# Will this change to a Trainium2 kernel pass its check?

The kernel runs 3 model parts in a row (gemma, jetmoe, whisper) on the 8 cores of one Trainium2 chip. It is written with Tile and Bass and kept as a source tree under src/, which a build step joins into one file. The check builds it, runs it in the instruction-level simulator with the race detector on, and compares the outputs with a reference. The source before the change passes.

## The change

~~~diff
--- a/src/whisper/order.py
+++ b/src/whisper/order.py
@@ -17,7 +17,7 @@
 from src.whisper.plan import core_registers, remote_tiles
 from src.whisper.project import co_projection, o_projection, residual, residual_columns
 from src.whisper.self_attn import (
-    evacuate_qk, evacuate_v, gather_mixC, gather_mixO, ln1_moments, ln1_normalize, ln1_transpose, project_qkv, self_mix,
+    evacuate_qk, evacuate_v, gather_mixC, gather_mixO, ln1_normalize, ln1_transpose, project_qkv, self_mix,
     self_mix_transpose, self_scores, self_softmax, self_transposes, self_transposes_c, swap_c,
 )
 from src.whisper.vectors import constants, feature_columns, late_constants, more_constants, qkv_bias, row_tables
@@ -46,6 +46,8 @@
     k.background.settle()
     yield
     k.ex.settle()
+    k.background.run("T10 T11 T20 K10 K11")
+    k.background.settle()
 def connect(k, handed):
     (x,) = handed.columns(D)
     k.x = x[0:T, :]
@@ -53,9 +55,6 @@
     load_next(k)
 def self_attention(k):
     run, warm = k.background.run, partial(keep_warm, k)
-    ln1_moments(k)
-    run("T10 T11 T20 K10 K11", load=False)
-    k.background.settle()
     ln1_normalize(k)
     ln1_transpose(k)
     warm(4, 4)
--- a/src/whisper/self_attn.py
+++ b/src/whisper/self_attn.py
@@ -5,12 +5,11 @@
 from src.common.norms import row_moments, rsqrt_by_log
 from src.common.softmax import divide, exponentials, row_maximum
 from src.whisper.config import CW, D, NK, SCALE, T
-def ln1_moments(k):
+def ln1_normalize(k):
+    nc = k.nc
     st = k.tile("work", "ln1_st", [T, 3, 6], F32)
-    k.ln1_mv = k.tile("work", "ln1_mv", [T, 2], F32)
-    row_moments(k.nc, k.ln1_mv[:], st[:], k.x)
-def ln1_normalize(k):
-    nc, mv = k.nc, k.ln1_mv
+    mv = k.tile("work", "ln1_mv", [T, 2], F32)
+    row_moments(nc, mv[:], st[:], k.x)
     rstd = k.tile("work", "ln1_rstd", [T, 1], F32)
     rsqrt_by_log(nc, rstd[:], mv[:, 1:2], eps=k.eps[:T])
     k.xn = k.tile("early", "xn", [T, D])
~~~

## Review

The change moves the background run of T10 T11 T20 K10 K11 and a settle from self_attention into the function before connect, and merges ln1_moments into ln1_normalize. This read is to find out what src/whisper/order.py holds around those places and which function the moved lines join.

~~~text
$ cat -n src/whisper/order.py | sed -n '1,80p'
1	from functools import partial
2	from src.common.arena import Space
3	from src.common.base import F32
4	from src.common.exchange import Exchange
5	from src.common.matmul import keep_warm, make_zeros
6	from src.common.plan import KV_BANKS_BESIDE_SCORES, WHISPER, WHISPER_BANKS
7	from src.common.program import Layer
8	from src.common.steps import Background
9	from src.whisper.config import D, T
10	from src.whisper.cross_attn import (
11	    cross_mix, cross_norm, cross_out, cross_scores, cross_softmax, cross_spread, cross_transpose, gather_cmix,
12	)
13	from src.whisper.cross_kv import conflicts, kv_units, swap_k, swap_v
14	from src.whisper.cross_query import cross_q, cross_q_tiles, cross_qc_tile, fold_cq, spread_cq, swap_cq
15	from src.whisper.loads import late_weights, load_early, load_frames, load_next
16	from src.whisper.mlp import exchange_partials, final_residual, fold_up, gather_output, mlp, reduce_columns
17	from src.whisper.plan import core_registers, remote_tiles
18	from src.whisper.project import co_projection, o_projection, residual, residual_columns
19	from src.whisper.self_attn import (
20	    evacuate_qk, evacuate_v, gather_mixC, gather_mixO, ln1_moments, ln1_normalize, ln1_transpose, project_qkv, self_mix,
21	    self_mix_transpose, self_scores, self_softmax, self_transposes, self_transposes_c, swap_c,
22	)
23	from src.whisper.vectors import constants, feature_columns, late_constants, more_constants, qkv_bias, row_tables
24	class Whisper(Layer):
25	    def __init__(self, program):
26	        super().__init__(program, "whisper", Space(program.arena, "whisper", WHISPER, WHISPER_BANKS))
27	        self.mark = {}
28	        self.oT = None
29	def prepare(k):
30	    k.remote = remote_tiles(k)
31	    load_early(k)
32	    rows_sent = yield
33	    load_frames(k, rows_sent)
34	    k.nc.scalar.preload_act_table_set("natural_log_exp_and_others")
35	    make_zeros(k, "first")
36	    keep_warm(k, 9, 7)
37	    core_registers(k)
38	    constants(k)
39	    k.background = Background(k, kv_units(k), conflicts)
40	    k.lnA, out = feature_columns(k, k.rowsA, "early", "lnA", "columns", F32)
41	    out()
42	    qkv_bias(k)
43	    k.ex = Exchange(k.net, [tile[:] for tile in k.remote], sends=20, lanes=1, tally=True)
44	    k.ex.everyone(k.hello[:], k.second[:], repeat="R p q -> S (R p) q")
45	    k.background.run("T00 T01 k_bias K00a K01a K00b K01b")
46	    k.background.settle()
47	    yield
48	    k.ex.settle()
49	def connect(k, handed):
50	    (x,) = handed.columns(D)
51	    k.x = x[0:T, :]
52	    k.nc.scalar.preload_act_table_set("natural_log_exp_and_others")
53	    load_next(k)
54	def self_attention(k):
55	    run, warm = k.background.run, partial(keep_warm, k)
56	    ln1_moments(k)
57	    run("T10 T11 T20 K10 K11", load=False)
58	    k.background.settle()
59	    ln1_normalize(k)
60	    ln1_transpose(k)
61	    warm(4, 4)
62	    out = residual_columns(k)
63	    project_qkv(k, 0)
64	    project_qkv(k, 1)
65	    out()
66	    more_constants(k)
67	    evacuate_qk(k)
68	    swap_c(k)
69	    project_qkv(k, 2)
70	    self_transposes(k)
71	    run("M0 T21")
72	    self_scores(k, 0)
73	    self_scores(k, 1)
74	    evacuate_v(k)
75	    run("T30 K20 K21 T31")
76	    warm(1, 0)
77	    self_softmax(k, 0)
78	    self_softmax(k, 1)
79	    self_mix_transpose(k, (0, 1))
80	    warm(1, 0)
~~~

The lines showed that prepare is a generator: after its last yield it runs k.ex.settle(), the place where the moved run and settle go, and that the run of T10 to K11 loses load=False. This read is to find out what Background.run, its load argument and settle do.

~~~text
$ cat -n src/common/steps.py | sed -n '1,80p'
1	def run(steps, count=None):
2	    while count is None or count > 0:
3	        try:
4	            next(steps)
5	        except StopIteration:
6	            return
7	        if count is not None:
8	            count -= 1
9	def play(*steps):
10	    for step in steps:
11	        if callable(step):
12	            step()
13	        elif isinstance(step, tuple):
14	            run(*step)
15	        else:
16	            run(step)
17	class Background:
18	    def __init__(self, k, units, conflicts):
19	        self.k, self.units, self.conflicts = k, units, conflicts
20	        self.copy_out, self.pending, self.loads = None, "", []
21	    def run(self, names, load=True):
22	        for name in names.split():
23	            assert not (self.pending and self.conflicts(self.pending, name)), (self.pending, name)
24	            copy_out = self.units.pop(name)()
25	            self.settle()
26	            self.copy_out, self.pending = copy_out, name
27	            if self.loads and load:
28	                self.loads.pop(0)(self.k.last)
29	    def settle(self):
30	        if self.copy_out:
31	            self.copy_out()
32	        self.copy_out, self.pending = None, ""
33	    def load_rest(self, instruction):
34	        while self.loads:
35	            self.loads.pop(0)(instruction)
~~~

Background.run builds a unit, settles the unit before it, and with load=True pops one entry of self.loads if the list holds any; the list starts empty; settle calls the pending copy_out. This read is to find out what units T10, T11, T20, K10 and K11 read, write and allocate, and what conflicts forbids.

~~~text
$ cat -n src/whisper/cross_kv.py | sed -n '1,80p'
1	from src.common.base import ALU, BF16, F32, P, ts
2	from src.common.evacuate import copy, shifted
3	from src.common.matmul import accumulate, turn
4	from src.common.plan import KV_BANKS
5	from src.whisper.config import HF, NF, NK
6	from src.whisper.vectors import vector_units
7	ON_ACT = (1, 2)
8	def conflicts(pending, name):
9	    return pending[0] == "T" and name[0] != "T" and pending[1] == name[1]
10	def kv_units(k):
11	    nc = k.nc
12	    k.space.lay(k, "memT", memT=[P, NK, HF])
13	    k.space.lay(k, "remote", kn=[P, 2 * HF], kco=[P, HF], vn=[P, NF, 320])
14	    k.space.lay(k, "remote", F32, b_ckf=[P, 3])
15	    k.kv_banks = list(KV_BANKS)
16	    def bank():
17	        k.kv_banks.append(k.kv_banks.pop(0))
18	        return k.kv_banks[-1]
19	    def frames(f):
20	        return slice(128 * f, 128 * f + 128)
21	    def transpose(f, half):
22	        def unit():
23	            pt = k.bank("memT", [P, 5, 128], BF16, turn=half)
24	            blocks = [k.mem[f][:, 5 * half + a :: NK] for a in range(5)]
25	            k.last = turn(nc, [pt[:, a, :] for a in range(5)], blocks, k.const.ident)
26	            dst = k.memT[:, 5 * half : 5 * half + 5, frames(f)]
27	            return lambda: copy(nc, "scalar" if half or f in ON_ACT else "vector", dst, pt[:])
28	        return unit
29	    def k_heads(f, n):
30	        cell = {}
31	        dst, bias = k.kn[:, HF * n + 128 * f : HF * n + 128 * f + 128], k.b_ckf[:, n : n + 1]
32	        cols = slice(192 * n, 192 * n + 128)
33	        def multiply(half):
34	            pairs = [(k.w_ck[half][:, a, cols], k.memT[:, 5 * half + a, frames(f)]) for a in range(5)]
35	            k.last = accumulate(nc, cell["ps"][:], pairs, start=half == 0, stop=half == 1)
36	        def first():
37	            cell["ps"] = k.bank(bank(), [P, 128])
38	            multiply(0)
39	        def second():
40	            multiply(1)
41	            return lambda: shifted(nc, "scalar" if n or f in ON_ACT else "vector", dst, cell["ps"][:], bias)
42	        def whole():
43	            first()
44	            return second()
45	        return first, second, whole
46	    def k_middle(f):
47	        def unit():
48	            ps = k.bank(bank(), [P, 128])
49	            for a in range(NK):
50	                for b in range(2):
51	                    nc.tensor.matmul(
52	                        ps[ts(b, 64), :], lhsT=k.w_ck[a // 5][:, a % 5, 128:192], rhs=k.memT[:, a, frames(f + b)],
53	                        start=a == 0, stop=a == NK - 1,
54	                    )
55	            def out():
56	                for b in range(2):
57	                    shifted(nc, "scalar", k.kco[0:64, frames(f + b)], ps[ts(b, 64), :], k.b_ckf[ts(b, 64), 2:3])
58	            return out
59	        return unit
60	    def v_frames(f):
61	        cell = {}
62	        def multiply(half):
63	            pairs = [(k.memT[:, 5 * half + a, frames(f)], k.w_cv[half][:, a, :]) for a in range(5)]
64	            k.last = accumulate(nc, cell["ps"][:], pairs, start=half == 0, stop=half == 1)
65	        def first():
66	            cell["ps"] = k.bank(bank(), [P, 320])
67	            multiply(0)
68	        def second():
69	            ps = cell["ps"]
70	            multiply(1)
71	            return lambda: nc.vector.tensor_tensor(out=k.vn[:, f, :], in0=ps[:], in1=k.b_cvb[:], op=ALU.add)
72	        return [first, second]
73	    k_bias, norms, own, v_bias = vector_units(k, bank)
74	    units = dict(k_bias=k_bias, norms=norms, own=own, v_bias=v_bias)
75	    for f in range(NF):
76	        v = v_frames(f)
77	        for n in range(2):
78	            units[f"T{f}{n}"] = transpose(f, n)
79	            for part, unit in zip(("a", "b", ""), k_heads(f, n)):
80	                units[f"K{f}{n}{part}"] = unit
~~~

The units use banks through k.bank and KV_BANKS. The filling of loads in Background is not yet seen. This grep is to find out who resumes prepare, what runs around it, and where the list loads is filled.

~~~text
$ grep -rnE 'prepare|connect\(|background|\.loads|handed|self_attention' src
src/jetmoe/dispatch.py:36:def slot_scales_prepare(k):
src/jetmoe/order.py:11:    evacuate_gathered, gather_tile, norm_scales, slot_scales, slot_scales_prepare, sum_squares, transpose_half,
src/jetmoe/order.py:15:from src.jetmoe.loads import keep_own_rows, load_routed, load_shared, load_small
src/jetmoe/order.py:36:def receive(k, handed):
src/jetmoe/order.py:37:    k.x = handed.columns(D)
src/jetmoe/order.py:74:def connect(k):
src/jetmoe/order.py:81:    slot_scales_prepare(k)
src/jetmoe/order.py:127:def handed(k):
src/whisper/order.py:15:from src.whisper.loads import late_weights, load_early, load_frames, load_next
src/whisper/order.py:29:def prepare(k):
src/whisper/order.py:39:    k.background = Background(k, kv_units(k), conflicts)
src/whisper/order.py:45:    k.background.run("T00 T01 k_bias K00a K01a K00b K01b")
src/whisper/order.py:46:    k.background.settle()
src/whisper/order.py:49:def connect(k, handed):
src/whisper/order.py:50:    (x,) = handed.columns(D)
src/whisper/order.py:54:def self_attention(k):
src/whisper/order.py:55:    run, warm = k.background.run, partial(keep_warm, k)
src/whisper/order.py:58:    k.background.settle()
src/whisper/order.py:94:    run = k.background.run
src/whisper/order.py:98:    k.background.settle()
src/whisper/order.py:99:    k.background.loads += k.stream.one_by_one(late_weights(k))
src/whisper/order.py:105:    k.background.run("V%d0 V%d1" % (f, f), load=load)
src/whisper/order.py:106:    k.background.settle()
src/whisper/order.py:109:    bg, run = k.background, k.background.run
src/whisper/order.py:152:    k.background.load_rest(k.mark["x2s"])
src/schedule.py:14:        whisper.self_attention(w)
src/schedule.py:16:        w.background.loads += jetmoe.stores(j)
src/schedule.py:27:    jetmoe.receive(j, gemma.handed(g))
src/schedule.py:42:    jetmoe.connect(j)
src/schedule.py:47:    head, tail = whisper.prepare(w), jetmoe.combine(j)
src/schedule.py:54:    whisper.connect(w, jetmoe.handed(j))
src/gemma/order.py:11:from src.gemma.loads import load_attention, load_columns, load_down, load_first_group, load_gate_up
src/gemma/order.py:175:def handed(k):
src/common/steps.py:20:        self.copy_out, self.pending, self.loads = None, "", []
src/common/steps.py:27:            if self.loads and load:
src/common/steps.py:28:                self.loads.pop(0)(self.k.last)
src/common/steps.py:34:        while self.loads:
src/common/steps.py:35:            self.loads.pop(0)(instruction)
~~~

The grep pointed to src/schedule.py line 47 as the place that drives whisper.prepare and jetmoe.combine; loads is filled at schedule.py line 16 and order.py line 99. This read is to find out where the last section of prepare runs relative to combine and connect.

~~~text
$ cat -n src/schedule.py | sed -n '1,70p'
1	from src.common.steps import run
2	from src.gemma import order as gemma
3	from src.jetmoe import order as jetmoe
4	from src.whisper import order as whisper
5	def run_layers(program):
6	    with program.tc.manual_schedule():
7	        g, j, w = gemma.Gemma(program), jetmoe.Jetmoe(program), whisper.Whisper(program)
8	        gemma.attention(g)
9	        gemma.first_group(g)
10	        gemma_to_jetmoe(g, j)
11	        jetmoe.before_routed(j)
12	        jetmoe.routed(j)
13	        jetmoe_to_whisper(j, w)
14	        whisper.self_attention(w)
15	        whisper.self_output(w)
16	        w.background.loads += jetmoe.stores(j)
17	        whisper.cross_attention(w)
18	        whisper.cross_mixing(w)
19	        whisper.cross_output(w)
20	def gemma_to_jetmoe(g, j):
21	    mlp, tail = gemma.other_groups(g), gemma.output(g, first=jetmoe.D)
22	    run(mlp, 1)
23	    jetmoe.begin(j)
24	    run(mlp)
25	    run(tail, 1)
26	    jetmoe.prefetch(j, after=g.hidden_sent)
27	    jetmoe.receive(j, gemma.handed(g))
28	    for t in range(3):
29	        run(tail, 1)
30	        if t == 0:
31	            jetmoe.load_routed(j, 1)
32	        jetmoe.route(j, t)
33	    gemma.store(g, 0)
34	    gemma.store(g, 1)
35	    run(tail, 1)
36	    jetmoe.tile_ahead(j, 0, between=lambda: run(tail, 1))
37	    jetmoe.tile_ahead(j, 1)
38	    run(tail, 1)
39	    jetmoe.load_routed(j, 2, after=g.last_finished)
40	    jetmoe.last_tiles(j)
41	    run(tail)
42	    jetmoe.connect(j)
43	    gemma.store(g, 2)
44	    gemma.store(g, 3)
45	    jetmoe.load_routed(j, 3)
46	def jetmoe_to_whisper(j, w):
47	    head, tail = whisper.prepare(w), jetmoe.combine(j)
48	    run(head, 1)
49	    run(tail, 1)
50	    head.send(j.rows_sent)
51	    run(tail)
52	    run(head)
53	    jetmoe.fallback(j)
54	    whisper.connect(w, jetmoe.handed(j))
~~~

The banks and regions are defined in src/common/plan.py, which src/whisper/order.py line 6 imports. This read is to find out the byte ranges and PSUM banks of the two layers that overlap in time.

~~~text
$ cat -n src/common/plan.py | sed -n '1,80p'
1	from src.common.arena import check_apart
2	CONST = (210688, 2304)
3	GEMMA = {
4	    "h2": (0, 18432),
5	    "hid0": (18432, 18432),
6	    "hid1": (36864, 18432),
7	    "hid2": (55296, 18432),
8	    "hid3": (73728, 18432),
9	    "wo": (92160, 9216),
10	    "wr": (101376, 9216),
11	    "w0": (110592, 24576),
12	    "w1": (135168, 24576),
13	    "w2": (159744, 24576),
14	    "keep": (184320, 26368),
15	}
16	GEMMA_Y = (162176, 18432)
17	JETMOE = {
18	    "ring": (0, 90112),
19	    "hs_all": (90112, 11264),
20	    "mine": (106496, 4096),
21	    "xT": (110592, 16384),
22	    "recv": (126976, 8192),
23	    "rows": (135168, 8064),
24	    "ws": (143232, 11264),
25	    "early": (154496, 5248),
26	    "x": (162176, 18432),
27	    "late": (180608, 3712),
28	    "keep": (184320, 23808),
29	    "next": (208128, 2560),
30	}
31	DENSE = {"w": (110592, 24576), "hid": (143232, 11264), "x": (188416, 19712)}
32	WHISPER = {
33	    "remote": (0, 32768),
34	    "first": (32768, 57344),
35	    "memT": (90112, 16384),
36	    "late": (106496, 28672),
37	    "early": (135168, 8064),
38	    "wide": (143232, 18944),
39	    "work": (180608, 27520),
40	    "x": (208128, 2560),
41	}
42	GEMMA_BANKS = {
43	    "xT": (0, 1, 6), "rot": 7, "k": 2, "v": 3, "q": (4, 5),
44	    "scores": 6, "turned": 1, "mix": 7,
45	    "gain": (7, 2), "y": (2, 3), "row_y": 1, "row_x": 1, "sum_y": 0, "sum_x": 6, "x1T": 0, "r2": 6,
46	    "w_gate": (4, 2), "w_up": (5, 3),
47	    "w_gate_piped": (0, 2, 4), "w_up_piped": (1, 3, 5),
48	    "y2": (6, 5), "row_z": (0, 0, 0, 1), "sum_z": (7, 7, 7, 0),
49	}
50	DOWN_BANKS = ((0, 3), (3, 3), (6, 3), (9, 3), (12, 2), (14, 2))
51	CUT_BANKS = ({"vector": 0, "scalar": 1}, {"vector": 2, "scalar": 3}, {"vector": 4}, {"scalar": 5})
52	TURN_BANKS = ((6, 7), (6, 7), (0, 1), (4, 5))
53	SUM_BANKS = ({"vector": 2, "scalar": 3}, {"vector": 6, "scalar": 7}, {"vector": 6}, {"scalar": 7})
54	WHISPER_BANKS = {
55	    "b_qkv": 2, "columns": 5,
56	    "x_own": 3, "hT": (7, 5), "qk": 6, "v": 7, "qk_turned": 5, "qkc_turned": 7,
57	    "self_scores": (6, 5, 7), "self_P": 6, "self_mix": 5,
58	    "project": (5, 6), "gram": 7,
59	    "memT": (0, 1),
60	    "cq_rows": 0, "cq_gb": 5, "cq": 7, "cq_turned": 7, "cqc": 5,
61	    "scores": (0, 3), "P": (0, 1, 3, 4), "norm": 0, "mix": 2, "mix_c": 5,
62	    "up_gb": 4, "x2_turned": 7, "up": (0, 1, 2, 3, 4), "ln3": 6, "down": (7, 5, 0), "reduce": 4,
63	}
64	KV_BANKS = [2, 3, 4]
65	KV_BANKS_BESIDE_SCORES = [6, 7]
66	check_apart([JETMOE[r] for r in ("ws", "early", "late")], [GEMMA[r] for r in ("hid0", "h2", "wo")])
67	check_apart([WHISPER[r] for r in ("first", "memT", "early")], [JETMOE[r] for r in ("mine", "recv", "ws", "keep")])
68	check_apart([WHISPER[r] for r in ("remote", "first", "memT", "early")], DENSE.values())
69	check_apart([JETMOE["x"], JETMOE["next"]], [*DENSE.values(), *(WHISPER[r] for r in WHISPER if r != "x")])
70	assert GEMMA_Y == JETMOE["x"] and JETMOE["next"] == WHISPER["x"]
~~~

The grep showed src/jetmoe/order.py line 127 as the handed function and line 47 of schedule.py names combine. This read is to find out what combine does before the last section of prepare runs.

~~~text
$ cat -n src/jetmoe/order.py | sed -n '70,140p'
70	        sum_squares(k, b)
71	    for h in range(2):
72	        transpose_half(k, 3, h, "vector")
73	    norm_scales(k, 1)
74	def connect(k):
75	    remote = [k.hs_all[:], k.sx[0:OWN, :], k.x_next[:], *(tile[:] for tile in k.y_recv)]
76	    k.ex = Exchange(k.net, remote, sends=3 + len(BATCHES) + 2, lanes=len(BATCHES) + 1)
77	def before_routed(k):
78	    shared_products(k, 0)
79	    hs = [shared_activate(k, 0)]
80	    shared_products(k, 1)
81	    slot_scales_prepare(k)
82	    slot_scales(k)
83	    hs.append(shared_activate(k, 1))
84	    evacuate_gathered(k, (ND - 1,))
85	    shared_products(k, 2)
86	    shared_turn(k, 0, hs[0])
87	    evacuate_gathered(k, range(0, 4))
88	    shared_turn(k, 1, hs[1])
89	    hs.append(shared_activate(k, 2))
90	    evacuate_gathered(k, range(4, BLOCKS_BEFORE))
91	    shared_products(k, 3)
92	    shared_turn(k, 2, hs[2])
93	def routed(k):
94	    p = k.pipe
95	    keep_own_rows(k)
96	    gate_section(k, p)
97	    sent = shared_gather_send(k)
98	    load_window_starts(k)
99	    up_start_section(k, p)
100	    for arrival in sent:
101	        k.ex.announce(arrival)
102	    up_section(k, p)
103	    down_section(k, p)
104	def combine(k):
105	    shared = shared_rows_exchange(k)
106	    rows = [send_rows(k, i) for i in range(len(BATCHES))]
107	    k.rows_sent = k.ex.last_send
108	    yield
109	    k.ex_root = Exchange(k.net, [k.y[:]], sends=len(BATCHES), lanes=len(BATCHES), stream="root")
110	    k.ex.announce(shared)
111	    for i, groups in enumerate(BATCHES):
112	        for g in groups:
113	            start_sums(k, g)
114	        k.ex.announce(rows[i])
115	        for g in groups:
116	            finish_sums(k, g)
117	            copy_sums(k, g)
118	        hand_on(k, i)
119	    for i in range(len(BATCHES)):
120	        collect(k, i)
121	    k.ex_root.root_arrived([k.y[:]])
122	    k.ex.settle()
123	def fallback(k):
124	    flag = k.nc.values_load(k.flag[:], min_val=0, max_val=N_CORES * E + E)
125	    with k.tc.If(flag > 0):
126	        recompute_dense(k)
127	def handed(k):
128	    return Handed([k.x_next[:]])
129	def stores(k):
130	    return [lambda _, b=b: store(k, b) for b in range(TB)]
~~~

The lines showed that the last section of prepare runs after combine and before jetmoe.fallback, so units T10 to K11 now stand ahead of a conditional block that recomputes. This grep is to find out where recompute_dense, k.bank, root_arrived and hand_on are defined.

~~~text
$ grep -rnE 'def (recompute_dense|bank|lay|tile|settle|root_arrived|hand_on|collect|turn|accumulate|copy|shifted|load|one_by_one|after|remote_tiles|check_apart|keep_warm|make_zeros|row_moments|columns|constants|qkv_bias|vector_units)\b' src
src/jetmoe/fallback.py:91:def recompute_dense(k):
src/jetmoe/combine.py:28:def hand_on(k, i):
src/jetmoe/combine.py:30:def collect(k, i):
src/whisper/cross_kv.py:16:    def bank():
src/whisper/plan.py:3:def remote_tiles(k):
src/whisper/vectors.py:7:def constants(k):
src/whisper/vectors.py:43:def qkv_bias(k):
src/whisper/vectors.py:57:def vector_units(k, bank):
src/common/evacuate.py:2:def copy(nc, engine, out, src):
src/common/evacuate.py:17:def shifted(nc, engine, out, src, bias):
src/common/handover.py:4:    def columns(self, n):
src/common/arena.py:9:def check_apart(one, other):
src/common/arena.py:19:    def bank(self, name, shape, dtype, bank):
src/common/arena.py:32:    def tile(self, region, name, shape, dtype=BF16, at=None):
src/common/arena.py:40:    def lay(self, owner, region, dtype=BF16, **shapes):
src/common/arena.py:50:    def bank(self, role, shape, dtype=F32, turn=0):
src/common/stream.py:62:    def load(self, name, loads, after=None, flight=SLOTS, **how):
src/common/stream.py:94:    def one_by_one(self, pieces):
src/common/steps.py:29:    def settle(self):
src/common/matmul.py:3:def accumulate(nc, out, pairs, start=True, stop=True, raises=None, **how):
src/common/matmul.py:20:def turn(nc, outs, blocks, ident, raises=None):
src/common/matmul.py:38:def make_zeros(k, region, columns=512):
src/common/matmul.py:41:def keep_warm(k, n, bank):
src/common/exchange.py:99:    def root_arrived(self, buffers):
src/common/exchange.py:110:    def settle(self):
src/common/norms.py:18:def row_moments(nc, out, partial, x, width=512):
src/build.py:158:def load(name):
~~~

The plan lines gave "memT" banks 0 and 1, KV_BANKS 2, 3 and 4, and DENSE ranges beside memT (90112 to 106496); the grep pointed to fallback.py line 91 for recompute_dense. This read is to find out which bytes and banks the conditional block uses.

~~~text
$ cat -n src/jetmoe/fallback.py | sed -n '1,80p'
1	from functools import partial
2	import concourse.bass as bass
3	from src.common.arena import Space
4	from src.common.base import ACTF, ALU, AX, BF16, F32, I32, N_CORES, P, ts
5	from src.common.constants import select
6	from src.common.evacuate import scaled
7	from src.common.exchange import gather_over_cores, sum_over_cores
8	from src.common.matmul import accumulate, turn
9	from src.common.norms import rsqrt_by_root, square_sum
10	from src.common.plan import DENSE
11	from src.jetmoe.config import CAP, D, E, EPS, N_BANKS, ND, NF, OWN, T, TB, WIN
12	def overflow_limits(k):
13	    pool, n = k.nc.gpsimd, N_CORES + 1
14	    k.groups = k.tile("keep", "groups", [P, n])
15	    pool.tensor_tensor(k.groups[:, 0:N_CORES], k.before[:, 1:n], k.before[:, 0:N_CORES], ALU.subtract)
16	    pool.memset(k.groups[:, N_CORES:n], 1.0)
17	    k.limit = k.tile("keep", "limit", [n, 1], F32)
18	    pool.memset(k.limit[:], float(WIN))
19	    select(pool, k.limit[:], ALU.not_equal, float(CAP), -N_CORES, 1, 0)
20	def overflow_counts(k):
21	    nc, n = k.nc, N_CORES + 1
22	    over = k.tile("keep", "over", [n, E + 1], F32)
23	    nc.vector.tensor_scalar(over[:, 0:E], k.routing["counts"], k.limit[:], None, ALU.is_gt)
24	    nc.vector.tensor_reduce(over[:, E : E + 1], over[:, 0:E], AX.X, ALU.add)
25	    k.over = k.tile("keep", "over16", [n, 1])
26	    nc.vector.tensor_copy(k.over[:], over[:, E : E + 1])
27	def overflow_flag(k):
28	    nc, n = k.nc, N_CORES + 1
29	    place = k.bank(4, [1, 1])
30	    nc.tensor.matmul(place[:], k.over[:], k.groups[0:n, N_CORES:n], start=True, stop=True)
31	    k.flag = k.tile("keep", "flag", [1, 1], I32)
32	    nc.vector.tensor_copy(k.flag[:], place[:])
33	class Scratch:
34	    def __init__(self, k):
35	        tile = Space(k.program.arena, "dense", DENSE, {}).tile
36	        self.w = tile("w", "w", [P, NF * 512])
37	        self.x, self.h, self.junk = (tile("x", n, [P, D]) for n in ("x", "h", "junk"))
38	        self.act = tile("x", "act", [P, 2 * P], F32)
39	        self.rows = [tile("x", f"rows{i}", [P, 512], F32) for i in range(2)]
40	        self.hid = tile("hid", "hid", [P, NF, P])
41	        self.hT = tile("hid", "hT", [P, ND, P])
42	        self.gates = tile("hid", "gates", [P, E])
43	        self.mine = tile("hid", "mine", [P, E], F32)
44	        self.ps = [k.bank(i, [P, 512]) for i in range(N_BANKS)]
45	        for n in ("weight", "ssq", "eps", "std", "rstd"):
46	            setattr(self, n, tile("hid", n, [P, 1], F32))
47	def gather_x(k):
48	    own, every = k.nc.dram_tensor("dense_own", [OWN, D], BF16), k.nc.dram_tensor("dense_x", [T, D], BF16)
49	    k.stream.aside(k.nc.gpsimd, [(own[:, :], k.sx[OWN:P, :])])
50	    gather_over_cores(k.tc, own[:, :], every[:, :])
51	    rows = every[:, :].rearrange("(p b) d -> p b d", b=TB)
52	    return lambda b: rows[:, bass.ds(b, 1), :].rearrange("p b d -> p (b d)")
53	def normalize(k, s, x_rows, tokens):
54	    nc, dve = k.nc, k.nc.vector
55	    k.stream.aside(nc.gpsimd, [(s.x[:], x_rows), (s.gates[:], k.ins["gates"][tokens, :])])
56	    dve.tensor_tensor(s.mine[:], s.gates[:], k.is_mine[:], ALU.mult)
57	    dve.tensor_reduce(s.weight[:], s.mine[:], AX.X, ALU.add)
58	    square_sum(nc, s.junk[:], s.x[:], s.ssq[:])
59	    dve.memset(s.eps[:], EPS)
60	    rsqrt_by_root(nc, s.rstd[:], s.std[:], s.ssq[:], 1.0 / D, s.eps[:])
61	    dve.tensor_scalar(s.h[:], s.x[:], s.rstd[:], None, ALU.mult)
62	    for j in range(ND):
63	        turned = s.ps[j % 2][:].bitcast(BF16)[:, 0:P]
64	        turn(nc, [turned], [s.h[:].rearrange("p (q j) -> p j q", j=ND)[:, j, :]], k.const.ident)
65	        scaled(nc, "vector", s.hT[:, j, :], turned, k.gT[:, j : j + 1])
66	def project(k, s):
67	    nc, n = k.nc, 2
68	    for f0 in range(0, NF, n):
69	        for m, name in enumerate(("w_gate", "w_up")):
70	            v = k.ins[name][:, :, :].rearrange("o (p j) f -> p (o j) f", p=P)
71	            w = s.w[:, ts(m, ND * n * P)].rearrange("p (j f) -> p j f", j=ND)
72	            k.stream.aside(nc.gpsimd, [(w, v[:, :, f0 * P : (f0 + n) * P])])
73	            for i in range(n):
74	                ps = s.ps[2 + 2 * m + i][:, 0:P]
75	                accumulate(nc, ps, [(w[:, j, ts(i, P)], s.hT[:, j, :]) for j in range(ND)])
76	                if m == 0:
77	                    nc.scalar.activation(s.act[:, ts(i, P)], ps, ACTF.Silu)
78	                else:
79	                    nc.vector.tensor_tensor(s.hid[:, f0 + i, :], ps, s.act[:, ts(i, P)], ALU.mult)
80	def project_down(k, s, part, tokens):
~~~

Hazards: memT or kn bytes against those of the fallback; the dense banks against the banks of T10 to K11; waits crossing the If. The grep put hand_on at combine.py line 28 and collect at line 30, both run before the last section of prepare. This read is to find out which banks and tiles those steps hold when T10 is built.

~~~text
$ cat -n src/jetmoe/combine.py | sed -n '1,80p'
1	from src.common.base import P, SP, ts
2	from src.common.evacuate import copy
3	from src.common.handover import spread_rows
4	from src.common.matmul import accumulate
5	from src.common.plan import SUM_BANKS
6	from src.jetmoe.config import batch_columns, BATCHES, GROUPS, in_batch, OWN, TB
7	def send_rows(k, i):
8	    pattern = "R (S r) u f -> S (R r) u f"
9	    return k.ex.scatter(k.y_recv[i][:], k.y_send[i][:], pattern, announce=False, lane=i > 0)
10	def sum_places(g):
11	    width, (_, at) = GROUPS[g][1] * P // len(SUM_BANKS[g]), in_batch(g)
12	    for n, (name, b) in enumerate(SUM_BANKS[g].items()):
13	        yield slice(at + n * width, at + (n + 1) * width), b, name
14	def start_sums(k, g):
15	    at = batch_columns(in_batch(g)[0]).start
16	    for cols, b, _ in sum_places(g):
17	        k.sums[b] = k.bank(b, [OWN, cols.stop - cols.start])
18	        sx = k.sx[:, at + cols.start : at + cols.stop]
19	        accumulate(k.nc, k.sums[b][:], [(k.pair[:], sx)], stop=False, skip_group_check=True)
20	def finish_sums(k, g):
21	    rows = k.y_recv[in_batch(g)[0]]
22	    for cols, b, _ in sum_places(g):
23	        pairs = [(k.weigh[:, u, :], rows[:, u, cols]) for u in range(2)]
24	        accumulate(k.nc, k.sums[b][:], pairs, start=False, skip_group_check=True)
25	def copy_sums(k, g):
26	    for cols, b, name in sum_places(g):
27	        copy(k.nc, name, k.mine[in_batch(g)[0]][:, cols], k.sums[b][:])
28	def hand_on(k, i):
29	    spread_rows(k.ex, k.x_next, k.mine[i][0 : OWN // TB, :], batch_columns(i))
30	def collect(k, i):
31	    cols, own = batch_columns(i), OWN // TB
32	    def pieces(rank):
33	        return [(k.y[ts(rank, own), b, cols], k.mine[i][ts(b, own), :]) for b in range(TB)]
34	    k.ex_root.root(pieces, [k.y[:]], settle=i == len(BATCHES) - 1, own=True, wait=False)
35	def store(k, b):
36	    for _, rank in k.net.peers.arms([SP]):
37	        if not rank:
38	            k.stream.store([(k.out[ts(b, P), :], k.y[:, b, :])])
~~~

Moved units also share k.kv_banks with k_bias. This read is to find out which bank k_bias takes and where k.b_ckf is written.

~~~text
$ cat -n src/whisper/vectors.py | sed -n '1,80p'
1	import concourse.bass as bass
2	from src.common.base import ALU, AX, BF16, F32, P
3	from src.common.constants import diagonal, select, up_to_diagonal
4	from src.common.evacuate import copy
5	from src.common.matmul import spread_row
6	from src.whisper.config import CW, EPS, NA, NB, NK, T, TC
7	def constants(k):
8	    nc = k.nc
9	    k.mask = k.tile("first", "mask", [T, T])
10	    up_to_diagonal(nc.gpsimd, k.mask[:])
11	    k.second = k.tile("first", "second", [1, 2])
12	    nc.vector.memset(k.second[:, 0:1], 0.0)
13	    nc.vector.memset(k.second[:, 1:2], 1.0)
14	    k.eps = k.tile("first", "eps", [P, 1], F32)
15	    nc.vector.memset(k.eps[:], EPS)
16	    k.space.lay(k, "first", QA=[P, 120], QB=[P, 120], QC=[P, 120])
17	    for t in (k.QA, k.QB, k.QC):
18	        nc.vector.memset(t[:], 0.0)
19	def more_constants(k):
20	    nc = k.nc
21	    k.every16 = k.tile("first", "every16", [P, 16])
22	    with nc.allow_low_precision("sums of one 1 and zeros"):
23	        nc.vector.tensor_reduce(
24	            out=k.every16[:], in_=k.const.ident[:].rearrange("p (r s) -> p s r", s=16), axis=AX.X, op=ALU.add
25	        )
26	def late_constants(k):
27	    for t in (k.kco, k.kcr):
28	        k.nc.gpsimd.memset(t[64:128, :], 0.0)
29	    k.mark["cleared"] = k.nc.gpsimd.memset(k.OUT[:], 0.0)
30	def row_tables(k):
31	    pool = k.nc.gpsimd
32	    k.space.lay(k, "first", sel=[120, 2, 128], tok=[120, 2, T], tokC=[120, TC])
33	    pool.memset(k.sel[:], 1.0)
34	    pool.memset(k.tok[:], 0.0)
35	    pool.memset(k.tokC[:], 0.0)
36	    for j, n in enumerate((NA, NB)):
37	        select(pool, k.sel[:, j, 0:64], ALU.is_ge, 0.0, n - 1, -1, 0)
38	        select(pool, k.sel[:, j, 64:128], ALU.is_ge, 0.0, -n, 1, 0)
39	        cols = k.tok[:, j, 0:NA] if j == 0 else k.tok[:, j, NA:T]
40	        diagonal(pool, cols)
41	        diagonal(pool, cols, n)
42	    diagonal(pool, k.tokC[:], 2 * NB)
43	def qkv_bias(k):
44	    ps = k.bank("b_qkv", [T, 3, CW])
45	    spread_row(k.nc, ps[:], k.b_qkv[:], k.const)
46	    k.b_qkvb = k.tile("early", "b_qkv_bc", [T, 3, CW])
47	    copy(k.nc, "scalar", k.b_qkvb[:], ps[:])
48	def feature_columns(k, rows, region, name, bank, dtype=BF16):
49	    nc, n = k.nc, rows.shape[0]
50	    ps = k.bank(bank, [P, NK, n])
51	    for a in range(NK):
52	        nc.tensor.matmul(ps[:, a, :], lhsT=rows[:, a::NK], rhs=k.const.ident[:n, :n], start=True, stop=True)
53	    cols = k.tile(region, name, [P, NK, n], dtype)
54	    return cols, lambda: copy(nc, "vector", cols[:], ps[:])
55	def own_columns(k, m):
56	    return bass.ds(k.col0 + m, CW // 2, 2)
57	def vector_units(k, bank):
58	    nc = k.nc
59	    def k_bias():
60	        ps = k.bank(bank(), [P, 3])
61	        one = k.const.ones[0:1, 0:1]
62	        for n in range(2):
63	            nc.tensor.matmul(ps[:, n : n + 1], lhsT=k.b_ck[:, 192 * n : 192 * n + 128], rhs=one, start=True, stop=True)
64	        for lo in (0, 64):
65	            nc.tensor.matmul(ps[lo : lo + 64, 2:3], lhsT=k.b_ck[:, 128:192], rhs=one, start=True, stop=True)
66	        return lambda: copy(nc, "vector", k.b_ckf[:], ps[:])
67	    def norms():
68	        k.lnB, out = feature_columns(k, k.rowsB, "work", "lnB", bank())
69	        return out
70	    def own():
71	        ps = k.bank(bank(), [80, 2, 7])
72	        for m in range(2):
73	            nc.tensor.matmul(
74	                ps[:, m, 0:4], lhsT=k.rowsB[:, own_columns(k, m)], rhs=k.const.ident[:4, :4], start=True, stop=True
75	            )
76	            nc.tensor.matmul(ps[:, m, 4:7], lhsT=k.rowsO[:, m::2], rhs=k.const.ident[:3, :3], start=True, stop=True)
77	        k.own = k.tile("work", "own", [80, 2, 7], F32)
78	        return lambda: copy(nc, "vector", k.own[:], ps[:])
79	    def v_bias():
80	        ps = k.bank(bank(), [P, 320])
~~~

The vectors lines put k_bias through bank(), so K10 and K11 take banks 2 and 3 by the rotation after K00a and K01a; combine sums banks 2, 3, 6 and 7 may still be wanted. This grep is to find out every user of k.sums, kv_banks, k.flag and hs_all.

~~~text
$ grep -rnE 'k\.sums|kv_banks|k\.flag|SUM_BANKS|KV_BANKS_BESIDE|ln1_mv|load=False|hs_all' src
src/jetmoe/fallback.py:31:    k.flag = k.tile("keep", "flag", [1, 1], I32)
src/jetmoe/fallback.py:32:    nc.vector.tensor_copy(k.flag[:], place[:])
src/jetmoe/shared.py:47:        sent.append(k.ex.everyone(k.hs_all[:, js, :], src, announce=False, lane=False, **how))
src/jetmoe/shared.py:52:    pairs = [(k.hs_all[:, j, ts(b, P)], k.wsd[:, j, :]) for j in range(FSJ)]
src/jetmoe/order.py:75:    remote = [k.hs_all[:], k.sx[0:OWN, :], k.x_next[:], *(tile[:] for tile in k.y_recv)]
src/jetmoe/order.py:124:    flag = k.nc.values_load(k.flag[:], min_val=0, max_val=N_CORES * E + E)
src/jetmoe/plan.py:27:    lay("hs_all", hs_all=[P, FSJ, T])
src/jetmoe/plan.py:32:    k.pipe, k.sums = Pipeline(k), {}
src/jetmoe/routed.py:86:        (p.sent, TB): [k.s_send, k.hs_all, k.wsd],
src/jetmoe/combine.py:5:from src.common.plan import SUM_BANKS
src/jetmoe/combine.py:11:    width, (_, at) = GROUPS[g][1] * P // len(SUM_BANKS[g]), in_batch(g)
src/jetmoe/combine.py:12:    for n, (name, b) in enumerate(SUM_BANKS[g].items()):
src/jetmoe/combine.py:17:        k.sums[b] = k.bank(b, [OWN, cols.stop - cols.start])
src/jetmoe/combine.py:19:        accumulate(k.nc, k.sums[b][:], [(k.pair[:], sx)], stop=False, skip_group_check=True)
src/jetmoe/combine.py:24:        accumulate(k.nc, k.sums[b][:], pairs, start=False, skip_group_check=True)
src/jetmoe/combine.py:27:        copy(k.nc, name, k.mine[in_batch(g)[0]][:, cols], k.sums[b][:])
src/whisper/cross_kv.py:15:    k.kv_banks = list(KV_BANKS)
src/whisper/cross_kv.py:17:        k.kv_banks.append(k.kv_banks.pop(0))
src/whisper/cross_kv.py:18:        return k.kv_banks[-1]
src/whisper/order.py:6:from src.common.plan import KV_BANKS_BESIDE_SCORES, WHISPER, WHISPER_BANKS
src/whisper/order.py:57:    run("T10 T11 T20 K10 K11", load=False)
src/whisper/order.py:116:    run("V10 V11", load=False)
src/whisper/order.py:120:    k.kv_banks[:] = KV_BANKS_BESIDE_SCORES
src/whisper/order.py:131:    value(k, 4, load=False)
src/whisper/order.py:133:    value(k, 5, load=False)
src/whisper/self_attn.py:10:    k.ln1_mv = k.tile("work", "ln1_mv", [T, 2], F32)
src/whisper/self_attn.py:11:    row_moments(k.nc, k.ln1_mv[:], st[:], k.x)
src/whisper/self_attn.py:13:    nc, mv = k.nc, k.ln1_mv
src/common/plan.py:19:    "hs_all": (90112, 11264),
src/common/plan.py:53:SUM_BANKS = ({"vector": 2, "scalar": 3}, {"vector": 6, "scalar": 7}, {"vector": 6}, {"scalar": 7})
src/common/plan.py:65:KV_BANKS_BESIDE_SCORES = [6, 7]
~~~

The listings showed that k.sums, set up empty at src/jetmoe/plan.py line 32, is filled and read in combine.py, that K10 and K11 follow copy_sums, and that load=False was tied to a list filled at order.py line 99, later than the moved run. Left open is how the library lowers waits across the If. Does the changed kernel pass?

## Verdict

1. The change moves T10, T11, T20, K10, K11 and their settle ahead of jetmoe.fallback and connect (schedule.py 52 to 54); row_moments now follows them.
2. load=True pops nothing there: the list starts empty (steps.py 20) and is filled at order.py 99 and schedule.py 16, both later.
3. Bytes: the units write memT and kn, which the copies of T00 and K00b wrote earlier. The memT range overlaps hs_all, read at shared.py 52 and listed as finished at routed.py 86. plan.py 68 checks both regions apart from DENSE.
4. Banks: T units take 0 and 1. The rotation gives k_bias 2, K00 3, K01 4, K10 2, K11 3. Sums in 2 and 3 are copied out in combine.py 27, traced earlier; likely Tile adds the takeover wait. The dense tiles take all banks (fallback.py 44) after settle has traced the copies.
5. Semaphores: k.ex.settle keeps its place ahead of the units.
6. The heaviest risk is waits crossing the If. Its lowering was not read, so it stays open; K01b's copy and the sum copies already cross it. Likely the kernel passes.

Forecast: passes.

## The check

~~~text
tile_stack_gemma_jetmoe_whisper.py: 50 modules, 3066 lines
Relative error of output 0 in the simulator: 7.891e-03
Relative error of output 1 in the simulator: 8.938e-03
Relative error of output 2 in the simulator: 1.001e-02
1 passed
~~~

## What the pass rests on

The check passed with relative errors up to 1.001e-02, so the kernel passes; the lowering across the If remains unshown. The settle after the moved run keeps K11's copy before the dense tile takes bank 3. This grep is to find out what lib says of a tile still read after its slot is taken.

~~~text
$ grep -rnE 'waiting for tile slot|released tile|after release|implicit(ly)? releas|use.after.(free|release)|overlapping tile|offset=.*overlap' lib/concourse
(library or docs, not printed)
~~~

The K11 product stands in bank 3 by the rotation of KV_BANKS, and plan.py line 56 gives bank 3 to x_own too. This grep is to find out which function takes the bank x_own, and so whether a second tile would take it ahead of M0.

~~~text
$ grep -rnE '"x_own"|def residual_columns|residual_columns\(' src
src/whisper/order.py:61:    out = residual_columns(k)
src/whisper/project.py:7:def residual_columns(k):
src/whisper/project.py:8:    pt = k.bank("x_own", [80, 2, T], BF16)
src/common/plan.py:56:    "x_own": 3, "hT": (7, 5), "qk": 6, "v": 7, "qk_turned": 5, "qkc_turned": 7,
~~~

This grep is to find out what docs say of a tile placed at an offset while an older tile there still has readers to come.

~~~text
$ grep -rnE 'offset=|same bytes|older tile|next tile on|takes? over|still used' docs/trainium-docs/programming-models/02-tile.md
(library or docs, not printed)
~~~

project.py line 8 showed residual_columns taking bank x_own, bank 3; 02-tile.md line 48 says, of SBUF and PSUM tiles placed by hand with offset=, that the first write to such a tile is held until earlier-written tiles sharing its bytes are used for the last time. Does leaving K11 unsettled before the fallback make the build find a cycle?

The settle after the moved run in prepare traces K11's copy out of bank 3 before jetmoe.fallback, whose dense tiles take all eight banks. Without it the copy stays pending until the run of M0 in self_attention, after the dense writes and after the x_own tile of residual_columns in bank 3. The first dense write to bank 3 must then wait for a last use that the manual order places behind it, so the kernel should be refused at the build as a deadlock.

~~~diff
--- a/src/whisper/order.py
+++ b/src/whisper/order.py
@@ -47,7 +47,6 @@
     yield
     k.ex.settle()
     k.background.run("T10 T11 T20 K10 K11")
-    k.background.settle()
 def connect(k, handed):
     (x,) = handed.columns(D)
     k.x = x[0:T, :]
~~~

Deadlock should be found by Tile's scheduler at the build: a write to a bank 3 tile likely waits for the slot held by K11's product tile, whose copy is traced later; the 8 cores should never run.

~~~text
tile_stack_gemma_jetmoe_whisper.py: 50 modules, 3065 lines
E   concourse.bass_interp.DeadlockException: Deadlock detected!
E   Tile jetmoe_3_149_8086 (needed by I-8063, BassTileConditionalBlock from src/jetmoe/order.py:125) is waiting for a slot of tag 'offset=6144 bytes=2048 bufs=1 align_bytes=32' of pool 'psum' (bufs=1); all of that tag's slots are held by whisper_3_145_8037.
E   If the tiles on a line above must be live at the same time, raise bufs= for their tag or give some of them another tag.
E   If tiles on the same bytes must be live at the same time, give one of them other bytes, for example with offset= or a larger ring window.
Core 0 deadlocked waiting for tile slot jetmoe_3_149_8086 (space=PSUM, bytes=262144, tag=Some("offset=6144 bytes=2048 bufs=1 align_bytes=32_psum_98")) in I-8063
(cores stuck: [0]; every core's waits and its program are in check.log)
1 failed
~~~

## Why

In the changed kernel, prepare in src/whisper/order.py settles the background after T10, T11, T20, K10 and K11, so K11's copy out of its bank 3 tile is traced before jetmoe.fallback, whose Scratch takes bank tiles of its own (src/jetmoe/fallback.py line 44). With that settle removed, Tile's scheduler stopped the build: jetmoe_3_149_8086, needed by the conditional block at src/jetmoe/order.py line 125, waited for the slot at offset 6144, bank 3, held by whisper_3_145_8037. The pass and this refusal bear out the order on bank 3; they do not isolate the memT and kn bytes or how other waits cross the If. In these runs, K11's copy traced ahead of the next write to a bank 3 tile held, and the same copy left pending past it failed.

Read before the verdict: src/whisper/order.py:1-80, src/common/steps.py:1-80, src/whisper/cross_kv.py:1-80, src/schedule.py:1-70, src/common/plan.py:1-80, src/jetmoe/order.py:70-140, src/jetmoe/fallback.py:1-80, src/jetmoe/combine.py:1-80, src/whisper/vectors.py:1-80.
